# Will this change to a Trainium2 kernel pass its check?

The kernel runs 3 model parts in a row (retnet, t5enc, opt) on the 8 cores of one Trainium2 chip. It is written with Tile and Bass and kept as a source tree under src/, which a build step joins into one file. The check builds it, runs it in the instruction-level simulator with the race detector on, and compares the outputs with a reference. The source before the change passes.

## The change

~~~diff
--- a/src/common/arena.py
+++ b/src/common/arena.py
@@ -7,7 +7,7 @@
     ("recv1", 12288),
     ("send", 15360),
     ("resid", 6144),
-    ("norm", 16448),
+    ("norm", 17984),
     ("act", 30720),
     ("att", 21504),
     ("const", 6144),
--- a/src/common/boundary.py
+++ b/src/common/boundary.py
@@ -24,6 +24,8 @@
     def send(self, g, tile):
         self.counts[g] = self.env.exchange.scatter(self.recv[g], tile.rearrange("p s i t -> p s (i t)"), self.slots[g])
         self.sent[g] = self.env.loom.clock
+        if g == self.groups - 1:
+            self.env.stream.hold()
     def rows(self, g):
         return slice(g * self.per, (g + 1) * self.per)
     def add_to(self, x, bias, after):
--- a/src/common/gather.py
+++ b/src/common/gather.py
@@ -5,6 +5,5 @@
     out, slot = flat.rearrange("p (r f) -> p r f", r=CORES), env.exchange.slot()
     count = env.exchange.gather(out, mine.rearrange("p k t -> p (k t)"), slot)
     env.exchange.arrived(slot, count, out)
-    env.stream.yield_to(env.hidden[chunk.home])
     return Gathered(flat.rearrange("p (r k t) -> p r k t", r=CORES, k=KT), chunk)
 
--- a/src/common/loom.py
+++ b/src/common/loom.py
@@ -1,6 +1,9 @@
 PE_COLS_PER_US = 1950.0
 def pe_us(matmuls, cols):
     return matmuls * max(cols, 60) / PE_COLS_PER_US
+def in_turn(*stages):
+    for stage in stages:
+        yield from stage
 class Task:
     def __init__(self, gen, due):
         self.gen, self.due, self.done, self.value = gen, due, False, None
--- a/src/common/outputs.py
+++ b/src/common/outputs.py
@@ -1,6 +1,7 @@
 from src.common.kinds import BF16, CORES, KT, MODEL, P
-ROUNDED, ROWS = 10816, 12352
-LANDING_US = 10.0
+ROWS = 13888
+LANDING_US = 12.0
+PITCH = MODEL + 64
 def emit(env, index, chunk, y, bank):
     nc, own = env.nc, chunk.own
     rows = env.arena.sbuf("norm", [own, MODEL], BF16, ROWS)
@@ -12,13 +13,13 @@
         cols = slice(h * half * P, (h + 1) * half * P)
         nc.vector.tensor_copy(rows[:, cols], turned.rearrange("t k p -> t (k p)"))
         yield 1.5
-    return env.loom.spawn(ship(env, index, chunk, rows))
-def ship(env, index, chunk, rows):
     landing, slot = env.landing[index][chunk.index], env.exchange.slot()
-    place = landing.rearrange("(j r t) f -> r j t f", r=CORES, j=chunk.tiles)
+    place = landing[:, :MODEL].rearrange("(j r t) f -> r j t f", r=CORES, j=chunk.tiles)
     count = env.exchange.to_root([(lambda rank: place[rank], rows, slot)])
+    return env.loom.spawn(store(env, index, chunk, landing, slot, count))
+def store(env, index, chunk, landing, slot, count):
     yield LANDING_US
     with env.tc.If(env.pid == 0):
         env.exchange.arrived(slot, count, landing)
-        env.nc.gpsimd.dma_start(out=env.outs[index][chunk.cols, :], in_=landing)
+        env.nc.gpsimd.dma_start(out=env.outs[index][chunk.cols, :], in_=landing[:, :MODEL])
 
--- a/src/common/residual.py
+++ b/src/common/residual.py
@@ -1,9 +1,9 @@
 from src.common.kinds import BF16, F32, KT, P
-from src.common.outputs import ROUNDED
+ROUNDED = 10816
 def streams(env, chunks):
     return [env.arena.sbuf("resid", [P, KT, c.own], F32, c.index * 3072) for c in chunks]
 def rounded(env, chunk, x):
-    y = env.arena.sbuf("norm", [P, KT, chunk.own], BF16, ROUNDED)
+    y = env.arena.sbuf("norm", [P, KT, chunk.own], BF16, ROUNDED + 1536 * chunk.index)
     env.nc.vector.tensor_copy(y, x)
     return y
 
--- a/src/common/settle.py
+++ b/src/common/settle.py
@@ -1,5 +1,4 @@
 from src.common.gather import gather
-from src.common.outputs import emit
 from src.common.residual import rounded
 class Turn:
     def __init__(self):
@@ -15,9 +14,11 @@
     norm = make_norm(x)
     yield from boundary.add_to(x, bias, norm.group)
     mine = yield from norm.finish()
+    hidden = gather(env, boundary.chunk, mine)
+    env.stream.release(env.hidden[boundary.chunk.home])
     env.turn.leave()
-    return gather(env, boundary.chunk, mine)
-def to_layer(env, boundary, x, bias, index, make_norms, bank):
+    return hidden
+def to_layer(env, boundary, x, bias, make_norms):
     yield from env.turn.take()
     yield from boundary.add_to(x, bias, None)
     y, hidden = rounded(env, boundary.chunk, x), []
@@ -25,7 +26,7 @@
         norm = make_norm()
         norm.group(slice(0, 16))
         hidden.append(gather(env, chunk, (yield from norm.finish())))
-    yield from emit(env, index, boundary.chunk, y, bank)
+    env.stream.release(env.hidden[boundary.chunk.home] if hidden else None)
     env.turn.leave()
-    return hidden
+    return y, hidden
 
--- a/src/common/stream.py
+++ b/src/common/stream.py
@@ -1,7 +1,7 @@
 from src.common.arena import REGIONS
 from src.common.kinds import BF16, P
 RING_BYTES = dict(REGIONS)["ring"]
-LANES = 10
+LANES = 3
 DONE = 16
 class Load:
     def __init__(self, src, cols):
@@ -27,7 +27,7 @@
 class Stream:
     def __init__(self, env, loads):
         self.env, self.waiting, self.live, self.head, self.count = env, list(loads), [], 0, 0
-        self.behind = None
+        self.held, self.behind = 0, None
         self.lanes = [env.tc.alloc_semaphore(f"weights{i}") for i in range(LANES)]
     def room(self, need):
         if not self.live:
@@ -39,7 +39,7 @@
             return 0 if need <= tail else None
         return self.head if self.head + need <= tail else None
     def pump(self, most=None):
-        while self.waiting and most != 0 and (at := self.room(self.waiting[0].nbytes)) is not None:
+        while self.waiting and not self.held and most != 0 and (at := self.room(self.waiting[0].nbytes)) is not None:
             most = None if most is None else most - 1
             load = self.waiting.pop(0)
             load.at, self.head = at, at + load.nbytes
@@ -56,8 +56,11 @@
                 nc.sync.keepalive_nop([nc.sync.lower_ap(self.behind)])
             nc.sync.dma_start(out=load.tile, in_=load.view()).then_inc(lane, DONE)
         self.behind = None
-    def yield_to(self, tile):
-        self.behind = tile
+    def hold(self):
+        self.held += 1
+    def release(self, tile):
+        self.held, self.behind = self.held - 1, tile
+        self.pump()
     def free(self, load):
         load.freed = True
         while self.live and self.live[0].freed:
--- a/src/opt/layer.py
+++ b/src/opt/layer.py
@@ -43,5 +43,5 @@
         x, bias = self.x[c.index], self.vec("b_down")
         if self.layer + 1 < LAYERS:
             return to_hidden(self.env, self.second[c.index], x, bias, lambda x: self.norm(c, self.layer + 1, "a"))
-        return to_layer(self.env, self.second[c.index], x, bias, 2, lambda y: [], OUT_BANK)
+        return to_layer(self.env, self.second[c.index], x, bias, lambda y: [])
 
--- a/src/retnet/layer.py
+++ b/src/retnet/layer.py
@@ -58,5 +58,5 @@
         def norms(y):
             env.nc.vector.tensor_copy(x, y)
             return [(c, lambda: Rms(env, x, c.own, self.gain("t5enc_g_a"), None, EPS, NORM_BANK))]
-        return to_layer(env, self.second[c.index], x, None, 0, norms, OUT_BANK)
+        return to_layer(env, self.second[c.index], x, None, norms)
 
--- a/src/schedule.py
+++ b/src/schedule.py
@@ -4,8 +4,9 @@
 from src.common.consts import Consts
 from src.common.env import Env
 from src.common.exchange import Exchange
-from src.common.kinds import BF16, CORES, ENGINES, KT, MODEL, P
-from src.common.loom import Loom
+from src.common.kinds import BF16, CORES, ENGINES, KT, P
+from src.common.loom import Loom, in_turn
+from src.common.outputs import PITCH, emit
 from src.common.settle import Turn
 from src.common.stream import Stream
 from src.common.tokens import LONG, SHORT
@@ -23,7 +24,7 @@
         flat = lambda name: arena.sbuf(name, [P, CORES * KT * 48], BF16)
         env.hidden, env.recv = [flat(f"hidden{c}") for c in range(2)], [flat(f"recv{c}") for c in range(2)]
         chunks = (LONG, LONG, SHORT)
-        env.landing = [[env.nc.dram_tensor(f"rows{i}_{c.index}", [c.width, MODEL], BF16)[:, :] for c in chunks[i]] for i in range(3)]
+        env.landing = [[env.nc.dram_tensor(f"rows{i}_{c.index}", [c.width, PITCH], BF16)[:, :] for c in chunks[i]] for i in range(3)]
         receives = [*env.hidden, *env.recv, *(t for pair in env.landing for t in pair)]
         env.exchange = stack.enter_context(Exchange(tc, receives, slots=80))
         stack.enter_context(tc.manual_schedule(engines=ENGINES))
@@ -77,12 +78,15 @@
     a, b = LONG
     t5 = T5enc(env, weights[0], x)
     side = Banks(env.arena, (6, 7))
-    hid = loom.join(done_a)[0]
+    y = [None, None]
+    y[0], (hid,) = loom.join(done_a)
     for part in "kvq":
         loom.run(t5.project(a, hid, part, env.banks))
-    hid = loom.join(done_b)[0]
+    y[1], (hid,) = loom.join(done_b)
+    t5.load_bias()
     for part in "kv":
         loom.run(t5.project(b, hid, part, env.banks))
+    loom.spawn(in_turn(*(emit(env, 0, c, y[c.index], 7) for c in LONG)))
     loom.braid((t5.attend(a), 20), (t5.project(b, hid, "q", side), 6.3))
     attend = t5.attend(b)
     out = t5.project_out(a, side)
@@ -94,12 +98,16 @@
     to_b = loom.spawn(t5.settle(b))
     loom.run(t5.gated(a, loom.join(to_a), env.banks), t5.down(a, env.banks))
     done_a = loom.spawn(t5.finish(a))
-    loom.run(t5.gated(b, loom.join(to_b), env.banks))
-    opt_layers(env, weights[1:], t5, done_a)
-def opt_layers(env, weights, t5, done):
+    gated = t5.gated(b, loom.join(to_b), env.banks)
+    loom.some(gated, 4)
+    y, hidden = loom.join(done_a)
+    loom.some(gated, 2)
+    loom.spawn(emit(env, 1, a, y, 7))
+    loom.run(gated)
+    opt_layers(env, weights[1:], t5, hidden)
+def opt_layers(env, weights, t5, hidden):
     loom = env.loom
     a, b = SHORT
-    hidden = loom.join(done)
     bufs = opt_plan.Buffers(env)
     filler = t5.down(LONG[1], env.banks)
     first, second = (Opt(env, i, weights[i], t5.opt_x, bufs) for i in range(2))
@@ -112,13 +120,15 @@
     loom.run(first.project_out(b))
     to_b = loom.spawn(first.settle(b))
     loom.run(filler)
-    loom.spawn(t5.finish(LONG[1]))
+    last = loom.spawn(t5.finish(LONG[1]))
     hidden = mlp(loom, first, (to_a, to_b))
+    loom.spawn(emit(env, 1, LONG[1], loom.join(last)[0], 3))
     tasks = []
     for c in SHORT:
         loom.run(all_parts(second, c, loom.join(hidden[c.index])), second.attend(c), second.project_out(c))
         tasks.append(loom.spawn(second.settle(c)))
-    mlp(loom, second, tasks)
+    for c, task in zip(SHORT, mlp(loom, second, tasks)):
+        loom.spawn(emit(env, 2, c, loom.join(task)[0], 3))
     while loom.tasks:
         loom.join(loom.tasks[0])
 def all_parts(opt, c, hidden):
--- a/src/t5enc/bias.py
+++ b/src/t5enc/bias.py
@@ -7,7 +7,7 @@
     for h in range(HEADS):
         row = src[h : h + 1, :]
         windows = bass.AP(tensor=row.tensor, offset=row.offset, ap=[[1, P], [1, BIAS_COLS]])
-        env.nc.scalar.dma_start(out=bufs.bias[:, h, :], in_=windows)
+        env.nc.sync.dma_start(out=bufs.bias[:, h, :], in_=windows)
 def window(bufs, h, query_tile, first, width):
     at = 640 - query_tile * P + first
     return bufs.bias[:, h, at : at + width]
--- a/src/t5enc/layer.py
+++ b/src/t5enc/layer.py
@@ -16,8 +16,9 @@
         self.env, self.w, self.x, self.bufs = env, weights, x, Buffers(env)
         self.evac, self.opt_x = Evac(env.nc), [None, None]
         self.first, self.second = [None, None], [None, None]
-        bias.load(env, self.bufs)
         self.soft = attend.softmax(env, self.bufs)
+    def load_bias(self):
+        bias.load(self.env, self.bufs)
     def project(self, c, hidden, part, banks):
         last, h = c is CHUNKS[-1], self.bufs.heads
         if part == "q":
@@ -41,7 +42,7 @@
         acts = [self.bufs.hid[c.index][:, e, :] for e in range(HIDDEN // P)]
         return partial_sums(self.env, self.w.down, acts, b, banks, self.evac, c is CHUNKS[-1])
     def finish(self, c):
-        return to_layer(self.env, self.second[c.index], self.x[c.index], None, 1, self.opt_norms if c.index == 0 else lambda y: [], OUT_BANK)
+        return to_layer(self.env, self.second[c.index], self.x[c.index], None, self.opt_norms if c.index == 0 else lambda y: [])
     def opt_norms(self, y):
         env, out = self.env, []
         for s in SHORT:
~~~

## Review

Nothing has been printed yet except the diff, which resizes the region norm, moves rows and rounded inside it, and adds the new methods hold and release. Which lines of src/ place tiles in the region norm or in the neighbouring regions, and which call PSUM banks, emit or yield_to?

~~~text
$ grep -rnE '"norm"|arena\.(sbuf|psum)|OUT_BANK|NORM_BANK|emit\(|yield_to|\.pump\(|Banks\(' src
src/retnet/layer.py:13:NORM_BANK, STAT_BANK, OUT_BANK = 7, 6, 6
src/retnet/layer.py:18:        self.turn, self.tables = Banks(env.arena, (4, 5, 6)), Tables(env, self.bufs)
src/retnet/layer.py:37:        self.attention[c.index] = Retention(self.env, c, self.bufs, Banks(self.env.arena, (4, 5)), STAT_BANK)
src/retnet/layer.py:48:        make = lambda x: Rms(self.env, x, c.own, self.gain("retnet_g_m"), None, EPS, NORM_BANK)
src/retnet/layer.py:60:            return [(c, lambda: Rms(env, x, c.own, self.gain("t5enc_g_a"), None, EPS, NORM_BANK))]
src/retnet/layer.py:61:        return to_layer(env, self.second[c.index], x, None, 0, norms, OUT_BANK)
src/retnet/ingest.py:13:        rows.append(env.arena.sbuf(region, [P, MODEL], BF16, at + j * 4096))
src/retnet/ingest.py:18:    stat = arena.sbuf("norm", [P, 4, count], F32, chunk.index * 64)
src/retnet/ingest.py:20:        junk, total = arena.sbuf("norm", [P, MODEL], BF16, 1024 + j % 2 * 4096), stat[:, 0, j : j + 1]
src/retnet/ingest.py:39:    rows = arena.sbuf("norm", [chunk.own, MODEL], BF16, 9216)
src/retnet/tables.py:6:        tile = lambda shape, dtype, at: env.arena.sbuf("att", shape, dtype, bufs.temp + at)
src/retnet/project.py:18:    temp = [arena.sbuf("att", [P, chunk.width], F32, bufs.temp + i * 1536) for i in range(4)]
src/retnet/project.py:37:        stat = env.arena.sbuf("att", [P, 2], F32, bufs.temp + 6144 + n * 32)
src/retnet/project.py:38:        wide = env.arena.sbuf("att", [P, VALUE], F32, bufs.temp + 6400 + n % 2 * 2048)
src/retnet/retention.py:19:            faded = self.env.arena.sbuf("att", [P, chunk.width], BF16, bufs.rows + r * 768)
src/retnet/retention.py:26:        self.square = arena.sbuf("att", [P, VT, chunk.width], BF16, bufs.squares)
src/retnet/retention.py:27:        self.gated = arena.sbuf("send", [P, VT, chunk.width], F32, 0)
src/retnet/retention.py:41:        safe, scratch, scale = (arena.sbuf("send", [P, chunk.width], F32, 6144 + i * 1536) for i in range(3))
src/schedule.py:23:        flat = lambda name: arena.sbuf(name, [P, CORES * KT * 48], BF16)
src/schedule.py:31:        env.banks = Banks(arena, (0, 1, 2, 3))
src/schedule.py:44:    env.stream.pump(1)
src/schedule.py:46:    env.stream.pump()
src/schedule.py:79:    side = Banks(env.arena, (6, 7))
src/common/norm.py:11:        return self.env.arena.sbuf("norm", shape, dtype, at)
src/common/outputs.py:4:def emit(env, index, chunk, y, bank):
src/common/outputs.py:6:    rows = env.arena.sbuf("norm", [own, MODEL], BF16, ROWS)
src/common/arena.py:10:    ("norm", 16448),
src/common/arena.py:42:        t = self.arena.sbuf(self.region, shape, dtype, self.at)
src/common/settle.py:28:    yield from emit(env, index, boundary.chunk, y, bank)
src/common/stream.py:46:            load.tile = self.env.arena.sbuf("ring", [P, load.k, load.width], BF16, at)
src/common/stream.py:59:    def yield_to(self, tile):
src/common/stream.py:65:        self.pump()
src/common/attention.py:16:        return self.env.arena.sbuf("att", shape, dtype, self.at + at)
src/common/boundary.py:11:        tile = self.arena.sbuf("send", [P, CORES, per, own], BF16, self.at)
src/common/boundary.py:41:        part = self.env.arena.sbuf("norm", [P, 4, self.size], F32, 0)
src/common/gather.py:8:    env.stream.yield_to(env.hidden[chunk.home])
src/common/residual.py:4:    return [env.arena.sbuf("resid", [P, KT, c.own], F32, c.index * 3072) for c in chunks]
src/common/residual.py:6:    y = env.arena.sbuf("norm", [P, KT, chunk.own], BF16, ROUNDED)
src/opt/layer.py:10:NORM_BANK, OUT_BANK = 3, 3
src/opt/layer.py:33:        return LayerNorm(self.env, self.x[c.index], c.own, get("g"), get("b"), EPS, NORM_BANK)
(46 lines in all)
~~~

The grep listed the tiles of norm: outputs.py line 6, residual.py line 6, boundary.py line 41, norm.py line 11 and retnet/ingest.py lines 18, 20 and 39; OUT_BANK is 6 for retnet and 3 for opt. Arena.sbuf is the call behind all of them. How does src/common/arena.py place a region and take its total?

~~~text
$ cat -n src/common/arena.py | sed -n '1,80p'
1	from src.common.kinds import P, size_of
2	REGIONS = (
3	    ("ring", 65536),
4	    ("hidden0", 12288),
5	    ("hidden1", 12288),
6	    ("recv0", 12288),
7	    ("recv1", 12288),
8	    ("send", 15360),
9	    ("resid", 6144),
10	    ("norm", 16448),
11	    ("act", 30720),
12	    ("att", 21504),
13	    ("const", 6144),
14	)
15	BANK = 2048
16	class Arena:
17	    def __init__(self, sbuf, psum):
18	        self.pools, self.at, self.count = (sbuf, psum), {}, 0
19	        base = 0
20	        for name, size in REGIONS:
21	            self.at[name] = (base, size)
22	            base += size
23	        self.total = base
24	    def sbuf(self, region, shape, dtype, at=0):
25	        base, size = self.at[region]
26	        need = size_of(dtype)
27	        for n in shape[1:]:
28	            need *= n
29	        assert at + need <= size, (region, shape, at, need, size)
30	        return self._tile(self.pools[0], shape, dtype, base + at)
31	    def bank(self, index, shape, dtype):
32	        return self._tile(self.pools[1], shape, dtype, index * BANK)
33	    def _tile(self, pool, shape, dtype, offset):
34	        assert shape[0] <= P
35	        self.count += 1
36	        name = f"t{self.count}"
37	        return pool.tile(list(shape), dtype, name=name, tag=name, bufs=1, offset=offset)
38	class Carve:
39	    def __init__(self, arena, region, at=0):
40	        self.arena, self.region, self.at = arena, region, at
41	    def tile(self, shape, dtype):
42	        t = self.arena.sbuf(self.region, shape, dtype, self.at)
43	        need = size_of(dtype)
44	        for n in shape[1:]:
45	            need *= n
46	        self.at += -(-need // 32) * 32
47	        return t
48	class Banks:
49	    def __init__(self, arena, indices):
50	        self.arena, self.indices, self.turn = arena, indices, 0
51	    def take(self, shape, dtype):
52	        self.turn += 1
53	        return self.arena.bank(self.indices[(self.turn - 1) % len(self.indices)], shape, dtype)
~~~

The diff shows emit now spawned as its own task and sent beside attention on bank 7, while its old caller ran it inside a turn. Which tasks does src/schedule.py spawn and run, and on which banks?

~~~text
$ cat -n src/schedule.py | sed -n '15,94p'
15	from src.retnet import plan as retnet_plan
16	from src.retnet.layer import Retnet
17	from src.t5enc import plan as t5enc_plan
18	from src.t5enc.layer import T5enc
19	def run(tc, ins, outs):
20	    with ExitStack() as stack:
21	        arena = Arena(stack.enter_context(tc.sbuf_pool(name="arena", bufs=1)), stack.enter_context(tc.psum_pool(name="banks", bufs=1)))
22	        env = Env(tc, ins, outs, arena)
23	        flat = lambda name: arena.sbuf(name, [P, CORES * KT * 48], BF16)
24	        env.hidden, env.recv = [flat(f"hidden{c}") for c in range(2)], [flat(f"recv{c}") for c in range(2)]
25	        chunks = (LONG, LONG, SHORT)
26	        env.landing = [[env.nc.dram_tensor(f"rows{i}_{c.index}", [c.width, MODEL], BF16)[:, :] for c in chunks[i]] for i in range(3)]
27	        receives = [*env.hidden, *env.recv, *(t for pair in env.landing for t in pair)]
28	        env.exchange = stack.enter_context(Exchange(tc, receives, slots=80))
29	        stack.enter_context(tc.manual_schedule(engines=ENGINES))
30	        env.loom, env.turn, env.sends = Loom(), Turn(), SendRing(arena)
31	        env.banks = Banks(arena, (0, 1, 2, 3))
32	        program(env)
33	def program(env):
34	    loom = env.loom
35	    weights = [retnet_plan.Weights(env.ins), t5enc_plan.Weights(env.ins), *(opt_plan.Weights(env.ins, i) for i in range(2))]
36	    a, b = LONG
37	    env.const = Consts(env)
38	    env.vectors = vectors = Vectors(env, bank=7)
39	    ret = Retnet(env, weights[0])
40	    env.stream = Stream(env, [x for w in weights for x in w.loads])
41	    rows = [ret.load_rows(a)]
42	    gains = vectors.load(0)
43	    ret.tables.load()
44	    env.stream.pump(1)
45	    rows.append(ret.load_rows(b))
46	    env.stream.pump()
47	    vectors.turn(0, gains)
48	    loom.run(ret.ingest(a, rows[0]))
49	    ret.tables.rotation(ret.turn)
50	    ret.tables.decay()
51	    loom.braid((ret.project(a, "q"), 6.3), (ret.ingest(b, rows[1]), 3.2))
52	    env.pid = env.nc.gpsimd.partition_id()
53	    loom.spawn(ret.own_stream())
54	    loom.run(ret.project(a, "k"))
55	    loom.run(ret.project(a, "v"), ret.project(a, "gate"), ret.scores(a), ret.project(b, "q"), ret.mix(a))
56	    norm = loom.spawn(ret.head_norm(a))
57	    loom.run(ret.project(b, "k"), ret.project(b, "v"))
58	    loom.join(norm)
59	    loom.run(ret.project_out(a))
60	    to_a = loom.spawn(ret.settle(a))
61	    for i in (1, 2):
62	        loom.spawn(vectors.later(i))
63	    loom.run(ret.project(b, "gate"), ret.scores(b), ret.mix(b))
64	    norm = loom.spawn(ret.head_norm(b))
65	    up = ret.up(a, loom.join(to_a))
66	    loom.some(up, 3)
67	    loom.join(norm)
68	    loom.run(ret.project_out(b))
69	    to_b = loom.spawn(ret.settle(b))
70	    loom.run(up, ret.down(a))
71	    done_a = loom.spawn(ret.finish(a))
72	    loom.run(ret.up(b, loom.join(to_b)), ret.down(b))
73	    done_b = loom.spawn(ret.finish(b))
74	    t5enc_then_opt(env, weights[1:], ret.x, done_a, done_b)
75	def t5enc_then_opt(env, weights, x, done_a, done_b):
76	    loom = env.loom
77	    a, b = LONG
78	    t5 = T5enc(env, weights[0], x)
79	    side = Banks(env.arena, (6, 7))
80	    hid = loom.join(done_a)[0]
81	    for part in "kvq":
82	        loom.run(t5.project(a, hid, part, env.banks))
83	    hid = loom.join(done_b)[0]
84	    for part in "kv":
85	        loom.run(t5.project(b, hid, part, env.banks))
86	    loom.braid((t5.attend(a), 20), (t5.project(b, hid, "q", side), 6.3))
87	    attend = t5.attend(b)
88	    out = t5.project_out(a, side)
89	    for _ in range(8):
90	        loom.some(out, 2)
91	        loom.some(attend, 1)
92	    to_a = loom.spawn(t5.settle(a))
93	    loom.run(out, attend, t5.project_out(b, side))
94	    to_b = loom.spawn(t5.settle(b))
~~~

The diff spawns emit and in_turn through the loom and uses loom.some and loom.braid, so the issue order depends on how tasks advance. How do spawn, join, run, some and braid in src/common/loom.py decide when a background task is stepped?

~~~text
$ cat -n src/common/loom.py | sed -n '1,75p'
1	PE_COLS_PER_US = 1950.0
2	def pe_us(matmuls, cols):
3	    return matmuls * max(cols, 60) / PE_COLS_PER_US
4	class Task:
5	    def __init__(self, gen, due):
6	        self.gen, self.due, self.done, self.value = gen, due, False, None
7	    def resume(self, clock):
8	        try:
9	            self.due = clock + next(self.gen)
10	        except StopIteration as end:
11	            self.done, self.value = True, end.value
12	class Loom:
13	    def __init__(self):
14	        self.clock, self.tasks = 0.0, []
15	    def spawn(self, gen):
16	        task = Task(gen, self.clock)
17	        self.tasks.append(task)
18	        return task
19	    def step(self, us):
20	        self.clock += us
21	        for task in self.tasks:
22	            while not task.done and task.due <= self.clock:
23	                task.resume(self.clock)
24	        self.tasks = [t for t in self.tasks if not t.done]
25	    def run(self, *stages):
26	        for stage in stages:
27	            for us in stage:
28	                self.step(us)
29	    def some(self, stage, steps):
30	        for _ in range(steps):
31	            self.step(next(stage))
32	    def braid(self, *shares):
33	        live = [[0.0, total, stage] for stage, total in shares]
34	        while live:
35	            one = min(live, key=lambda x: x[0] / x[1])
36	            try:
37	                us = next(one[2])
38	            except StopIteration:
39	                live.remove(one)
40	                continue
41	            one[0] += us
42	            self.step(us)
43	    def join(self, task):
44	        while not task.done:
45	            self.step(max(0.05, min(t.due for t in self.tasks) - self.clock))
46	        return task.value
~~~

arena.py lines 24 to 37 give each tile an explicit offset, in one pool for SBUF and another for PSUM banks, and lines 19 to 23 sum the regions; loom.py lines 19 to 28 can step a spawned generator at each yield of the stage in front, if it is due. The diff puts emit's bank 7 in reach of Banks(6, 7) of schedule.py line 79. How does emit take that bank, between which yields does it hold it, and what follows in ship?

~~~text
$ cat -n src/common/outputs.py | sed -n '1,26p'
1	from src.common.kinds import BF16, CORES, KT, MODEL, P
2	ROUNDED, ROWS = 10816, 12352
3	LANDING_US = 10.0
4	def emit(env, index, chunk, y, bank):
5	    nc, own = env.nc, chunk.own
6	    rows = env.arena.sbuf("norm", [own, MODEL], BF16, ROWS)
7	    half = KT // 2
8	    for h in range(2):
9	        turned = env.arena.bank(bank, [own, half, P], BF16)
10	        for k in range(half):
11	            nc.tensor.transpose(turned[:, k, :], y[:, h * half + k, :], env.const.identity)
12	        cols = slice(h * half * P, (h + 1) * half * P)
13	        nc.vector.tensor_copy(rows[:, cols], turned.rearrange("t k p -> t (k p)"))
14	        yield 1.5
15	    return env.loom.spawn(ship(env, index, chunk, rows))
16	def ship(env, index, chunk, rows):
17	    landing, slot = env.landing[index][chunk.index], env.exchange.slot()
18	    place = landing.rearrange("(j r t) f -> r j t f", r=CORES, j=chunk.tiles)
19	    count = env.exchange.to_root([(lambda rank: place[rank], rows, slot)])
20	    yield LANDING_US
21	    with env.tc.If(env.pid == 0):
22	        env.exchange.arrived(slot, count, landing)
23	        env.nc.gpsimd.dma_start(out=env.outs[index][chunk.cols, :], in_=landing)
~~~

outputs.py lines 9 to 14 take, fill and read the bank without a yield between, so the open side is another stage that holds bank 7 across its own yields while emit runs. The diff shows t5.project(b, hid, "q", side), with side on banks 6 and 7 in schedule.py line 79. Which files take banks, and in which lines?

~~~text
$ grep -rnE 'banks\.take|\.bank\(|side|def (project|queries|heads|keys|attend|scores)' src
src/retnet/layer.py:30:    def project(self, c, part):
src/retnet/layer.py:36:    def scores(self, c):
src/retnet/layer.py:43:    def project_out(self, c):
src/retnet/ingest.py:31:        turned = banks.take([P, chunk.width], BF16)
src/retnet/ingest.py:44:    turned = arena.bank(bank, [P, KT, chunk.own], BF16)
src/retnet/tables.py:19:            turned = banks.take([P, TOKENS], BF16)
src/retnet/mlp.py:8:        bank = banks.take([P, chunk.width], F32)
src/retnet/project.py:10:        bank = banks.take([P, chunk.width], F32)
src/retnet/project.py:31:        bank = banks.take([P, VALUE], F32)
src/retnet/project.py:32:        for side in range(2):
src/retnet/project.py:33:            chain(nc, bank[:, side * half : (side + 1) * half], [(hidden.block(k, j), panels.loads[side].tile[:, k, :]) for k in range(KT)])
src/retnet/project.py:35:                env.stream.free(panels.loads[side])
src/retnet/project.py:45:        bank = banks.take([P, chunk.width], F32)
src/retnet/retention.py:12:    def scores(self):
src/retnet/retention.py:17:            bank = self.banks.take([P, chunk.width], F32)
src/retnet/retention.py:30:            bank = self.banks.take([P, chunk.width], F32)
src/retnet/retention.py:39:        var = arena.bank(self.stat_bank, [P, chunk.width], F32)
src/schedule.py:79:    side = Banks(env.arena, (6, 7))
src/schedule.py:86:    loom.braid((t5.attend(a), 20), (t5.project(b, hid, "q", side), 6.3))
src/schedule.py:88:    out = t5.project_out(a, side)
src/schedule.py:93:    loom.run(out, attend, t5.project_out(b, side))
src/common/norm.py:17:        mean = self.env.arena.bank(self.bank, [P, self.own], F32)
src/common/outputs.py:9:        turned = env.arena.bank(bank, [own, half, P], BF16)
src/common/arena.py:53:        return self.arena.bank(self.indices[(self.turn - 1) % len(self.indices)], shape, dtype)
src/common/project_out.py:10:            bank = banks.take([P, chunk.width], F32)
src/common/vectors.py:28:        turned = self.env.arena.bank(self.bank, [P, P], BF16)
src/common/attention.py:33:    def scores(self, unit, turn):
src/common/attention.py:37:        bank = self.env.arena.bank(self.score_banks[turn % len(self.score_banks)], [P, parts, 512], F32)[:, :, :width]
src/common/attention.py:50:        bank = self.env.arena.bank(self.turn_banks[turn % len(self.turn_banks)], [P, n * P], BF16)
src/common/attention.py:60:            self.mixed[unit.tile] = self.env.arena.bank(self.mix_bank, [P, HEADS, WIDTH], F32)
src/common/attention.py:73:        last = self.env.arena.bank(self.last_bank, [P, HEADS * WIDTH // P, P], BF16)
src/common/heads.py:18:def project(env, panels, hidden, m, banks, last):
src/common/heads.py:20:    bank = banks.take([P, chunk.width], F32)
src/common/heads.py:24:def queries(env, panels, hidden, heads, scale, bias, banks, last):
src/common/heads.py:32:def keys(env, panels, hidden, heads, bias, banks, last):
src/common/heads.py:56:        turned = env.arena.bank(turn_bank, [P, PAIRS, P], BF16)
src/build.py:5:modules may use the same name. Not supported: "import *", imports of src modules inside a function, look-ups of a
src/opt/layer.py:18:    def project(self, c, hidden, part):
src/opt/layer.py:25:    def attend(self, c):
src/opt/layer.py:27:    def project_out(self, c):
(47 lines in all)
~~~

The grep showed src/common/norm.py line 17 taking a bank for mean, and opt/layer.py line 10 sets NORM_BANK to 3, the bank on which the diff spawns emit outside the turn. Does the norm keep its bank over yields, so that a bank taken by emit can fall between its groups, and where do its tiles in the region norm end?

~~~text
$ cat -n src/common/norm.py | sed -n '1,80p'
1	from src.common.kinds import ACT, ALU, BF16, F32, KT, P
2	from src.common.mm import chain
3	from src.common.rsqrt import rsqrt
4	SQ, SCALED, OUT, SCALE = 4096, 5632, 8704, 10240
5	class Norm:
6	    def __init__(self, env, x, own, gain, bias, eps, bank):
7	        self.env, self.x, self.own, self.gain, self.bias, self.eps, self.bank = env, x, own, gain, bias, eps, bank
8	        self.narrow = self.tile([P, KT, own], BF16, SQ)
9	        self.wide = self.tile([P, KT, own], F32, SCALED)
10	    def tile(self, shape, dtype, at):
11	        return self.env.arena.sbuf("norm", shape, dtype, at)
12	    def column(self, col, rows=slice(0, KT)):
13	        return col[:, rows].unsqueeze(2).broadcast_to([P, rows.stop - rows.start, self.own])
14	    def row(self, row):
15	        return row.unsqueeze(1).broadcast_to([P, KT, self.own])
16	    def average(self):
17	        mean = self.env.arena.bank(self.bank, [P, self.own], F32)
18	        chain(self.env.nc, mean, [(self.env.const.mean_model, self.narrow[:, k, :]) for k in range(KT)])
19	        return mean
20	    def scale_of(self, mean):
21	        v, scratch, out = (self.tile([P, self.own], F32, SCALE + i * 192) for i in range(3))
22	        self.env.nc.vector.tensor_scalar(v, mean, self.eps, None, op0=ALU.add)
23	        rsqrt(self.env.nc, out, v, scratch)
24	        return out
25	class Rms(Norm):
26	    def group(self, rows):
27	        nc = self.env.nc
28	        nc.scalar.activation(self.narrow[:, rows, :], self.x[:, rows, :], ACT.Square)
29	        nc.vector.tensor_tensor(self.wide[:, rows, :], self.x[:, rows, :], self.column(self.gain, rows), ALU.mult)
30	    def finish(self):
31	        yield 0.6
32	        scale = self.scale_of(self.average())
33	        out = self.tile([P, KT, self.own], BF16, OUT)
34	        self.env.nc.vector.tensor_tensor(out, self.wide, self.row(scale), ALU.mult)
35	        return out
36	class LayerNorm(Norm):
37	    def group(self, rows):
38	        self.env.nc.scalar.activation(self.narrow[:, rows, :], self.x[:, rows, :], ACT.Copy)
39	    def finish(self):
40	        nc = self.env.nc
41	        yield 0.5
42	        nc.vector.tensor_tensor(self.wide, self.x, self.row(self.average()), ALU.subtract)
43	        nc.scalar.activation(self.narrow, self.wide, ACT.Square)
44	        nc.vector.tensor_tensor(self.wide, self.wide, self.column(self.gain), ALU.mult)
45	        yield 1.0
46	        scale = self.scale_of(self.average())
47	        nc.vector.tensor_tensor(self.wide, self.wide, self.row(scale), ALU.mult)
48	        out = self.tile([P, KT, self.own], BF16, OUT)
49	        nc.vector.tensor_tensor(out, self.wide, self.column(self.bias), ALU.add)
50	        return out
~~~

norm.py lines 17 to 22 and 42 to 47 take and read mean with no yield between, so the norm holds no bank over a step; its tiles end at 10240 plus three of 192 bytes, which is 10816, where y starts. Do project, queries and turned values in src/common/heads.py, found through the take in line 20 and turn_bank in line 56, yield while a bank is unread?

~~~text
$ cat -n src/common/heads.py | sed -n '10,65p'
10	        self.k = [carve.tile([P, tokens], BF16) for _ in range(PAIRS)]
11	        self.v = carve.tile([P, tokens // P, HEADS * WIDTH], BF16)
12	        self.v_flat = [carve.tile([P, 384], BF16) for _ in range(PAIRS)]
13	        self.pending = []
14	        for h, q in enumerate(self.q):
15	            env.nc.gpsimd.memset(q[half(h + 1), :], 0.0)
16	def half(h):
17	    return slice(h % 2 * WIDTH, h % 2 * WIDTH + WIDTH)
18	def project(env, panels, hidden, m, banks, last):
19	    chunk = hidden.chunk
20	    bank = banks.take([P, chunk.width], F32)
21	    chain(env.nc, natural_order(bank, chunk.tiles), [(panels.column(k, m), hidden.natural(k)) for k in range(KT)])
22	    env.stream.used(panels, m, last)
23	    return bank
24	def queries(env, panels, hidden, heads, scale, bias, banks, last):
25	    for m in range(PAIRS):
26	        bank = project(env, panels, hidden, m, banks, last)
27	        for h in (2 * m, 2 * m + 1):
28	            rows, out = half(h), heads.q[h][half(h), hidden.chunk.cols]
29	            add = 0.0 if bias is None else bias[rows, m : m + 1]
30	            env.nc.vector.tensor_scalar(out, bank[rows, :], add, scale, op0=ALU.add, op1=ALU.mult)
31	        yield pe_us(KT, hidden.chunk.width)
32	def keys(env, panels, hidden, heads, bias, banks, last):
33	    for m in range(PAIRS):
34	        bank = project(env, panels, hidden, m, banks, last)
35	        out = heads.k[m][:, hidden.chunk.cols]
36	        if bias is None:
37	            env.nc.scalar.activation(out, bank, ACT.Copy)
38	        else:
39	            env.nc.scalar.activation(out, bank, ACT.Identity, bias=bias[:, m : m + 1])
40	        yield pe_us(KT, hidden.chunk.width)
41	def values(env, panels, hidden, heads, bias, banks, turn_bank, last):
42	    nc, chunk = env.nc, hidden.chunk
43	    for m in range(PAIRS):
44	        bank = project(env, panels, hidden, m, banks, last)
45	        flat = heads.v_flat[m][:, : chunk.width]
46	        if bias is None:
47	            nc.vector.tensor_copy(flat, bank)
48	        else:
49	            nc.vector.tensor_scalar(flat, bank, bias[:, m : m + 1], None, op0=ALU.add)
50	        yield pe_us(KT, chunk.width)
51	    heads.pending.append(env.loom.spawn(turn_values(env, chunk, heads, turn_bank)))
52	def turn_values(env, chunk, heads, turn_bank):
53	    nc = env.nc
54	    yield 0.8
55	    for j in range(chunk.tiles):
56	        turned = env.arena.bank(turn_bank, [P, PAIRS, P], BF16)
57	        for m in range(PAIRS):
58	            nc.tensor.transpose(turned[:, m, :], heads.v_flat[m][:, j * P : (j + 1) * P], env.const.identity)
59	        nc.scalar.activation(heads.v[:, chunk.first_tile + j, :], turned.rearrange("p m e -> p (m e)"), ACT.Copy)
60	        yield 0.6
~~~

heads.py lines 18 to 60 finish reading each bank before the next yield, so emit on bank 7 cannot split those stages. The diff cuts LANES from 10 to 3 and adds hold and release in src/common/stream.py. Which semaphore values do loads and waits use there, and can used or pump meet a load that hold has kept back?

~~~text
$ cat -n src/common/stream.py | sed -n '1,80p'
1	from src.common.arena import REGIONS
2	from src.common.kinds import BF16, P
3	RING_BYTES = dict(REGIONS)["ring"]
4	LANES = 10
5	DONE = 16
6	class Load:
7	    def __init__(self, src, cols):
8	        self.src, self.cols = src, cols
9	        self.k, self.width = src.shape[0] // P, cols.stop - cols.start
10	        self.nbytes = self.k * self.width * 2
11	        self.tile, self.at, self.freed = None, None, False
12	    def view(self):
13	        return self.src[:, self.cols].rearrange("(k p) c -> p k c", p=P)
14	class Panels:
15	    def __init__(self, src, width):
16	        self.width = width
17	        self.loads = [Load(src, slice(c, min(c + width, src.shape[1]))) for c in range(0, src.shape[1], width)]
18	    def column(self, k, m):
19	        i, c = divmod(m * P, self.width)
20	        return self.loads[i].tile[:, k, c : c + P]
21	    def last_of(self, m):
22	        i, c = divmod((m + 1) * P, self.width)
23	        if c == 0:
24	            return self.loads[i - 1]
25	        end = self.loads[-1].cols
26	        return self.loads[-1] if (m + 1) * P == end.stop else None
27	class Stream:
28	    def __init__(self, env, loads):
29	        self.env, self.waiting, self.live, self.head, self.count = env, list(loads), [], 0, 0
30	        self.behind = None
31	        self.lanes = [env.tc.alloc_semaphore(f"weights{i}") for i in range(LANES)]
32	    def room(self, need):
33	        if not self.live:
34	            return 0
35	        tail = self.live[0].at
36	        if self.head > tail:
37	            if self.head + need <= RING_BYTES:
38	                return self.head
39	            return 0 if need <= tail else None
40	        return self.head if self.head + need <= tail else None
41	    def pump(self, most=None):
42	        while self.waiting and most != 0 and (at := self.room(self.waiting[0].nbytes)) is not None:
43	            most = None if most is None else most - 1
44	            load = self.waiting.pop(0)
45	            load.at, self.head = at, at + load.nbytes
46	            load.tile = self.env.arena.sbuf("ring", [P, load.k, load.width], BF16, at)
47	            self.issue(load)
48	            self.live.append(load)
49	    def issue(self, load):
50	        nc, lane, tiles = self.env.nc, self.lanes[self.count % LANES], [load.tile]
51	        self.count += 1
52	        if self.behind is not None:
53	            tiles.append(self.behind)
54	        with self.env.tc.tile_critical(name="weights", done={(lane, DONE): tiles}):
55	            if self.behind is not None:
56	                nc.sync.keepalive_nop([nc.sync.lower_ap(self.behind)])
57	            nc.sync.dma_start(out=load.tile, in_=load.view()).then_inc(lane, DONE)
58	        self.behind = None
59	    def yield_to(self, tile):
60	        self.behind = tile
61	    def free(self, load):
62	        load.freed = True
63	        while self.live and self.live[0].freed:
64	            self.live.pop(0)
65	        self.pump()
66	    def used(self, panels, m, last):
67	        if last and (load := panels.last_of(m)):
68	            self.free(load)
~~~

stream.py lines 50 to 57 give load n the lane n modulo LANES, a DMA on nc.sync and an increment of DONE; with three lanes loads n and n+3 share one, and lines 41 to 57 write out no wait for load n. Which widths do the plans give Panels, so how many loads fit the 65536-byte ring at once?

~~~text
$ grep -rnE 'Panels\(|WIDTH *=|PANEL|loads *=|^def panels|HIDDEN *=|KT *=|MODEL|send\(|scatter\(|load_bias|bias\.load' src
src/retnet/config.py:6:HIDDEN = 512
src/retnet/ingest.py:3:from src.common.kinds import ACT, ALU, BF16, CORES, F32, KT, MODEL, P
src/retnet/ingest.py:13:        rows.append(env.arena.sbuf(region, [P, MODEL], BF16, at + j * 4096))
src/retnet/ingest.py:20:        junk, total = arena.sbuf("norm", [P, MODEL], BF16, 1024 + j % 2 * 4096), stat[:, 0, j : j + 1]
src/retnet/ingest.py:25:    nc.vector.tensor_scalar(stat[:, 1, :], stat[:, 0, :], 1.0 / MODEL, EPS, op0=ALU.mult, op1=ALU.add)
src/retnet/ingest.py:39:    rows = arena.sbuf("norm", [chunk.own, MODEL], BF16, 9216)
src/retnet/plan.py:8:        get = lambda w, width: Panels(ins[f"retnet_{w}"][:, :], width)
src/retnet/plan.py:11:        self.loads = [x for w in (self.q, self.k, self.v, self.gate, self.o, self.up, self.down) for x in w.loads]
src/schedule.py:7:from src.common.kinds import BF16, CORES, ENGINES, KT, MODEL, P
src/schedule.py:26:        env.landing = [[env.nc.dram_tensor(f"rows{i}_{c.index}", [c.width, MODEL], BF16)[:, :] for c in chunks[i]] for i in range(3)]
src/common/outputs.py:1:from src.common.kinds import BF16, CORES, KT, MODEL, P
src/common/outputs.py:6:    rows = env.arena.sbuf("norm", [own, MODEL], BF16, ROWS)
src/common/stream.py:17:        self.loads = [Load(src, slice(c, min(c + width, src.shape[1]))) for c in range(0, src.shape[1], width)]
src/common/project_out.py:15:                boundary.send(g, out)
src/common/kinds.py:10:MODEL = 2048
src/common/kinds.py:11:KT = MODEL // P
src/common/consts.py:2:from src.common.kinds import ALU, BF16, MODEL, P
src/common/consts.py:13:        nc.gpsimd.memset(self.mean_model, 1.0 / MODEL)
src/common/exchange.py:18:    def scatter(self, out, src, slot):
src/common/heads.py:5:HEADS, WIDTH = 4, 64
src/common/boundary.py:24:    def send(self, g, tile):
src/common/boundary.py:25:        self.counts[g] = self.env.exchange.scatter(self.recv[g], tile.rearrange("p s i t -> p s (i t)"), self.slots[g])
src/opt/config.py:5:HIDDEN = 1024
src/opt/plan.py:8:        get = lambda w, width: Panels(ins[f"opt_{w}"][layer, :, :], width)
src/opt/plan.py:11:        self.loads = [x for w in (self.q, self.k, self.v, self.o, self.up, self.down) for x in w.loads]
src/t5enc/config.py:4:HIDDEN = 640
src/t5enc/layer.py:19:        bias.load(env, self.bufs)
src/t5enc/plan.py:9:        get = lambda w, width: Panels(ins[f"t5enc_{w}"][:, :], width)
src/t5enc/plan.py:13:        self.loads = [*self.q.loads, *self.k.loads, *self.v.loads, *self.o.loads, *both, *self.down.loads]
~~~

The grep gave MODEL 2048 and KT as MODEL // P, but not the panel widths, so the number of live loads stays unread. What decides a shared lane is how tile_critical handles a done semaphore: does docs/ say that a second critical on a semaphore waits for the first, or that the values are cumulative?

~~~text
$ grep -rnE 'tile_critical|done=\{|done semaphore|same semaphore|reuse.*semaphore|semaphore.*reuse' docs
(library or docs, not printed)
~~~

The grep pointed to programming-models/02-tile.md: line 118 says the body of a critical section is raw, and line 140 shows the done form that stream.py line 54 uses. What do the lines after 140 say about a second section on a semaphore whose earlier DMA is still in flight? This decides loads n and n+3 on one lane.

~~~text
$ cat -n docs/trainium-docs/programming-models/02-tile.md | sed -n '116,180p'
(library or docs, not printed)
~~~

The lines answered the lane question: for a semaphore listed in done=, Tile holds back this core's increment until the count of the section before it on that semaphore is complete (increments from other cores are not held back), so loads on a shared lane mix no counts. Bank hazards are closed for outputs.py, norm.py and heads.py, and the norm offsets for the tiles of norm.py, y and rows. Still open are SBUF capacity, a load kept back by hold when a stage needs it, the bias buffer's neighbours and exchange.py. Does the changed kernel pass the check?

## Verdict

1. The change takes emit out of the settle turn, moves rows and y in norm, holds the weight stream during exchanges, cuts LANES to 3, pads landing and moves the bias load to sync.
2. Norm bytes: norm.py tiles end at 10240 + 3 * 192 = 10816. With y of 1536 bytes per LONG chunk, the two y tiles end at 12352 and 13888, and rows at 13888 + 4096 = 17984, the new size. Closed for these tiles.
3. PSUM: the turn formerly kept emit and norms apart. Outputs.py lines 9-14, norm.py lines 17-22 and 42-47, and heads.py lines 18-60 fill and read each bank before a yield, and loom.py steps tasks at yields. Closed for these stages; attention.py and project_out.py were not opened.
4. Rows: in_turn orders the two retnet emits. The last two emits are spawned apart; that the first ends before the second starts is likely, not read.
5. Lanes: stream.py line 54 uses done, under which an increment waits for the previous section's count. Semaphore race closed.
6. Hold and release pair in the diff: hold at the last send, release after the gather, or without one where to_layer makes no norms. A waiting load has tile None; whether a stage meets one is open and likely not.
7. Arena grows from 211008 to 212544 bytes; the limit was not read, so capacity is open. The bias bytes, the landing pitch in exchange.py and gpsimd order are also open. The heaviest read risk, the shared bank, comes out safe.

Forecast: passes.

## The check

~~~text
tile_stack_retnet_t5enc_opt.py: 43 modules, 1402 lines
Relative error of output 0 in the simulator: 5.062e-03
Relative error of output 1 in the simulator: 6.643e-03
Relative error of output 2 in the simulator: 8.049e-03
1 passed
~~~

## What the pass rests on

The check passed, so capacity and the other open points did not fail it. The diff's schedule spawns both retnet emits after both joins, so y of chunk 0 must live while y of chunk 1 is written; the offset 1536 * chunk.index in residual.py gives them separate bytes. How does lib/concourse/tile.py treat an older pool tile used after an overlapping one is placed?

~~~text
$ grep -rnE 'waiting for tile slot|overlap.*(release|offset)|offset.*(overlap|release)|released tile|after release' lib/concourse
(library or docs, not printed)
~~~

The grep gave no line in tile.py, and pointed to lib/concourse/tile_autobufs.py, lines 3791 and 3926; the first speaks of a dependency of an allocation on the releases of earlier tiles that overlap it, unless the paths exclude each other. Which instruction becomes the release of the earlier tile in those lines, its last traced use or its last use before the new placement?

~~~text
$ cat -n lib/concourse/tile_autobufs.py | sed -n '3765,3830p'
(library or docs, not printed)
~~~

The lines showed that the writers of a new tile get a dependency on the release of the overlapping earlier tiles still on the list, unless the two lie on mutually exclusive paths; which use counts as release they did not show. In the changed schedule, y of chunk 0 is read by emit after y of chunk 1 is written. Does placing both at ROUNDED alone, with nothing else altered, make the check fail, and in which way?

The term 1536 * chunk.index in residual.py gives the two LONG y tiles separate bytes in norm. The changed schedule.py joins done_a and done_b before it spawns either emit, so the transposes of y[0] (outputs.py) come after rounded has written y[1]. On shared bytes the vector copy into y[1] would have to wait for the release of y[0], likely after those transposes, while on the tensor engine the norm and projections of chunk b, which need y[1], stand ahead of them. That is a cycle, and the kernel should fail with a deadlock at the build.

~~~diff
--- a/src/common/residual.py
+++ b/src/common/residual.py
@@ -3,7 +3,7 @@
 def streams(env, chunks):
     return [env.arena.sbuf("resid", [P, KT, c.own], F32, c.index * 3072) for c in chunks]
 def rounded(env, chunk, x):
-    y = env.arena.sbuf("norm", [P, KT, chunk.own], BF16, ROUNDED + 1536 * chunk.index)
+    y = env.arena.sbuf("norm", [P, KT, chunk.own], BF16, ROUNDED)
     env.nc.vector.tensor_copy(y, x)
     return y
 
~~~

A deadlock at the build is likely: Tile's scheduler should stop on a tile slot in norm, because the write of y for chunk 1 waits for the release of y for chunk 0, which emit reads later. No core should run.

~~~text
tile_stack_retnet_t5enc_opt.py: 43 modules, 1402 lines
E   concourse.bass_interp.DeadlockException: Deadlock detected!
E   Tile t352_2199 (needed by I-2200, InstTensorCopy from src/common/residual.py:7) is waiting for a slot of tag 't352' (without tag= or offset=, a tile's tag is its name) of pool 'arena' (bufs=1); live tiles on the bytes of that tag's free slots: t297_1904.
E   If tiles on the same bytes must be live at the same time, give one of them other bytes, for example with offset= or a larger ring window.
Core 0 deadlocked waiting for tile slot t352_2199 (space=SB, bytes=196608, tag=Some("t352_arena_95")) in I-2200
(cores stuck: [0]; every core's waits and its program are in check.log)
1 failed
~~~

## Why

In the changed kernel, src/schedule.py joins done_a and done_b before it spawns the retnet emits, so the transposes in src/common/outputs.py still have to read y[0] when rounded in src/common/residual.py writes y[1]. The offset ROUNDED + 1536 * chunk.index gives the two separate bytes in norm, and that version passed. With ROUNDED alone, Tile's scheduler deadlocked at the build: t352, needed by the copy at residual.py line 7, waited for a slot while t297 was live on its bytes. The runs do not isolate the lanes, hold and release, the banks or in_turn. In these versions, the retnet y tiles on shared bytes held where emit traced its reads of the first before the second was written, and deadlocked where those reads came after; separate bytes held with that later order.

Read before the verdict: src/common/arena.py:1-80, src/schedule.py:15-94, src/common/loom.py:1-75, src/common/outputs.py:1-26, src/common/norm.py:1-80, src/common/heads.py:10-65, src/common/stream.py:1-80, docs/trainium-docs/programming-models/02-tile.md:116-180.
